# Will this change to a Trainium2 kernel pass its check?

The kernel runs 3 model parts in a row (gptneo, yuan, nllbd) on the 8 cores of one Trainium2 chip. It is written with Tile and Bass and kept as a source tree under src/, which a build step joins into one file. The check builds it, runs it in the instruction-level simulator with the race detector on, and compares the outputs with a reference. The source before the change passes.

## The change

~~~diff
--- a/src/common/arena.py
+++ b/src/common/arena.py
@@ -12,12 +12,14 @@
         ("hidt", [128, 8, 128], BF16), ("part", [128, 8, 256], BF16), ("parts", [128, 8, 256], BF16),
         ("b_up", [1, 1024], BF16),
     )),
+    (B + 40960, 512, (("y0sq", [128, 256], BF16),)),
     (A, 65536, (("kv", [128, 32, 1024], BF16),)),
     (B, 65536, (("kt", [128, 32, 1024], BF16),)),
+    (B, 2048, (("gb3", [6, 1024], BF16),)),
     (D, 24576, (("w_qkv", [128, 3, 8, 512], BF16),)),
     (D, 24576, (
         ("mem", [128, 3, 1024], BF16), ("memt", [128, 8, 384], BF16), ("w_ck", [128, 8, 128], BF16),
-        ("w_cv", [128, 8, 128], BF16), ("kct", [128, 384], BF16), ("vc", [128, 384], BF16), ("gb3f", [128, 6, 8], F32),
+        ("w_cv", [128, 8, 128], BF16), ("kct", [128, 384], BF16), ("vc", [128, 384], BF16),
         ("pick", [8, 8, 128], BF16), ("causal", [128, 128], BF16),
     )),
     (B, 65536, (
@@ -45,16 +47,16 @@
     (E + 24576, END - E - 24576, (
         ("ident", [128, 128], BF16), ("perm", [128, 128], BF16), ("unperm", [128, 128], BF16), ("ones", [1, 128], BF16), ("mhalf", [128, 1], F32),
         ("gb_rows", [32, 128], BF16), ("gb", [128, 32], F32), ("b_down", [1, 256], BF16),
-        ("g_next", [128, 2], BF16), ("g_next32", [128, 2], F32), ("stats", [128, 4, 6], F32), ("mv", [128, 2], F32),
-        ("rstd", [128, 1], F32), ("x_own", [128, 256], BF16), ("y0", [128, 256], BF16), ("y0sq", [128, 256], BF16),
+        ("g_next", [1, 256], BF16), ("turns", [1, 192], BF16), ("g_next32", [128, 2], F32), ("stats", [128, 4, 6], F32), ("mv", [128, 2], F32),
+        ("rstd", [128, 1], F32), ("x_own", [128, 256], BF16), ("y0", [128, 256], BF16),
         ("msg0", [128, 129], F32), ("msgs0", [128, 8, 129], F32), ("y0_all", [128, 8, 256], BF16),
-        ("w_o", [128, 16, 256], BF16), ("cos", [128, 128], BF16), ("sin", [128, 64], BF16),
+        ("w_o", [128, 16, 256], BF16), ("cos", [128, 128], F32), ("sin", [128, 64], F32),
         ("ms", [128, 1], F32), ("rs", [128, 1], F32), ("q16", [128, 256], BF16), ("v16", [128, 256], BF16),
         ("s_new", [128, 2], F32), ("p_new", [128, 2], F32), ("shift", [128, 2], F32), ("sum", [128, 2], F32), ("tot", [128, 2], F32),
         ("of8", [128, 8], F32), ("mask", [128, 128], F32), ("inv0", [128, 128], BF16), ("inv1", [128, 128], BF16),
         ("diag0", [128, 128], BF16), ("diag1", [128, 128], BF16),
         ("mixt", [128, 256], BF16), ("mixes", [128, 8, 256], BF16), ("y1", [128, 256], BF16),
-        ("gb3", [128, 6, 8], BF16), ("own3", [7, 128], BF16), ("wide3", [2, 1024], BF16), ("up3", [4, 128], BF16),
+        ("gb3f", [128, 6, 8], F32), ("own3", [7, 128], BF16), ("wide3", [2, 1024], BF16), ("up3", [4, 128], BF16),
     )),
 )
 def spots():
--- a/src/common/names.py
+++ b/src/common/names.py
@@ -4,7 +4,7 @@
 RING, LOAD = 8, 16
 SEMAPHORES = (
     *(f"ring{i}" for i in range(RING)),
-    "boot", "mask", "rows", "small", "cos", "sent",
+    "boot", "mask", "rows", "small", "cos", "vec_pe", "vec_dve", "sent",
     "n1_dve", "n1_pe", "n1_act", "up_pe", "up_act", "down_pe", "down_act", "down_dve",
     "sum_pe", "sum_act", "sum_dve",
     "got_parts", "got_y0t", "got_y0",
--- /dev/null
+++ b/src/common/vectors.py
@@ -0,0 +1,6 @@
+def columns(k, out, row, step, i):
+    n = row.shape[0]
+    return k.pe.matmul(out, row[:, i::step], k.at["ident"][0:n, 0:n])
+def spread(k, out, row):
+    return k.pe.matmul(out, k.at["ones"][:, :], row)
+
--- a/src/gptneo/config.py
+++ b/src/gptneo/config.py
@@ -4,8 +4,9 @@
 EPS = 1e-05
 X_LOADS = 0
 UP_LOADS = 2
-DOWN_LOADS = 18
-END_LOADS = 34
+END_UP = 18
+DOWN_LOADS = END_UP + 12
+END_LOADS = 46
 SHARDS = {
     "gptneo_w_up": (None, ("core_a", "core_b", "hbm")),
     "gptneo_b_up": (("core_a", "core_b", "hbm"),),
--- a/src/gptneo/finish.py
+++ b/src/gptneo/finish.py
@@ -1,6 +1,5 @@
 from src.common import exchange
 from src.common.names import ACT, BF16, OP
-from src.gptneo.load import SMALL
 def emit(k):
     at, sem = k.at, k.sem
     acc = k.bank[4][:, 0:256]
@@ -17,13 +16,12 @@
         at["y0sq"][:, :], at["y0"][:, :], ACT.Square, accum_out=at["msg0"][:, 128:129]
     ).then_inc(sem["sum_act"], 1)
     k.pe.wait_ge(sem["sum_dve"], 1)
+    k.pe.wait_ge(sem["vec_dve"], 4)
     for i in range(2):
         k.pe.transpose(
             k.bank16(5)[:, i * 128 : i * 128 + 128], at["y0"][:, i::2], at["ident"][:, :]
         ).then_inc(sem["sum_pe"], 1)
-    k.dve.wait_ge(sem["small"], 16 * SMALL)
-    k.dve.tensor_copy(at["g_next32"][:, :], at["g_next"][:, :]).then_inc(sem["sum_dve"], 1)
-    k.dve.wait_ge(sem["sum_dve"], 2)
+    k.dve.wait_ge(sem["vec_dve"], 3)
     k.dve.wait_ge(sem["sum_pe"], 3)
     for i in range(2):
         k.dve.tensor_scalar(
@@ -31,6 +29,6 @@
             at["g_next32"][:, i : i + 1], None, op0=OP.mult,
         ).then_inc(sem["sum_dve"], 1)
     k.pool.wait_ge(sem["sum_act"], 1)
-    k.pool.wait_ge(sem["sum_dve"], 4)
+    k.pool.wait_ge(sem["sum_dve"], 3)
     exchange.gather(k, at["msgs0"][:, :, :], at["msg0"][:, :], "got_y0t")
 
--- a/src/gptneo/load.py
+++ b/src/gptneo/load.py
@@ -1,13 +1,14 @@
 from concourse import bass
 from src.gptneo import config
 SMALL = 4
-def loads(k):
-    x, halves = k.ins["gptneo_x"][:, :], (slice(0, 1024), slice(1024, 2048))
-    up = k.ins["gptneo_w_up"][:, :].rearrange("(t p) n -> p t n", p=128)
-    down = k.ins["gptneo_w_down"][:, :].rearrange("(t p) n -> p t n", p=128)
-    out = [(k.at["x"][:, c], x[:, c], None) for c in halves]
-    out += [(k.at["w_up"][:, t, :], up[:, t, :], None) for t in range(16)]
-    return out + [(k.at["w_down"][:, j, c], down[:, j, c], None) for j in range(8) for c in halves]
+HALVES = slice(0, 1024), slice(1024, 2048)
+def up(k):
+    x, w = k.ins["gptneo_x"][:, :], k.ins["gptneo_w_up"][:, :].rearrange("(t p) n -> p t n", p=128)
+    out = [(k.at["x"][:, c], x[:, c], None) for c in HALVES]
+    return out + [(k.at["w_up"][:, t, :], w[:, t, :], None) for t in range(16)]
+def down(k):
+    w = k.ins["gptneo_w_down"][:, :].rearrange("(t p) n -> p t n", p=128)
+    return [(k.at["w_down"][:, j, c], w[:, j, c], None) for j in range(8) for c in HALVES]
 def rows(k):
     g, b = k.ins["gptneo_g_m"][:], k.ins["gptneo_b_m"][:]
     return [
@@ -20,7 +21,7 @@
     return [
         (k.at["b_up"][:, :], k.ins["gptneo_b_up"][:].unsqueeze(0)),
         (k.at["b_down"][:, :], k.ins["gptneo_b_down"][:].unsqueeze(0)),
-        (k.at["g_next"][:, :], k.ins["yuan_g_a"][:].rearrange("(p i) -> p i", i=2)),
+        (k.at["g_next"][:, :], k.ins["yuan_g_a"][:].unsqueeze(0)),
         (k.at["x_own"][:, :], x),
     ]
 
--- a/src/nllbd/load.py
+++ b/src/nllbd/load.py
@@ -3,8 +3,7 @@
     vec = lambda n: k.ins[f"nllbd_{n}"][:]
     out = []
     for u, n in enumerate(config.NORMS):
-        out.append((k.at["gb3"][:, 2 * u, :], vec(f"g_{n}").rearrange("(p t) -> p t", t=8)))
-        out.append((k.at["gb3"][:, 2 * u + 1, :], vec(f"b_{n}").rearrange("(p t) -> p t", t=8)))
+        out += [(k.at["gb3"][2 * u + i : 2 * u + i + 1, :], vec(f"{c}_{n}").unsqueeze(0)) for i, c in enumerate("gb")]
     out += [(k.at["own3"][i : i + 1, :], vec(n).unsqueeze(0)) for i, n in enumerate(config.OWN)]
     out += [(k.at["wide3"][i : i + 1, :], vec(n).unsqueeze(0)) for i, n in enumerate(config.WIDE)]
     return out + [(k.at["up3"][:, :], vec("b_up").rearrange("(j n) -> j n", n=128))]
--- a/src/nllbd/memory.py
+++ b/src/nllbd/memory.py
@@ -1,12 +1,10 @@
 from src.common import bias, pe
 from src.common.names import ACT, LOAD, RING
 from src.nllbd import config
-from src.nllbd.load import SMALL
 def emit(k):
     at, sem = k.at, k.sem
     for i in range(config.MEM_LOADS, config.MEM_LOADS + 5):
         k.pe.wait_ge(sem[f"ring{i % RING}"], LOAD * (i // RING + 1))
-    k.pe.wait_ge(sem["small3"], 16 * SMALL)
     k.pe.wait_ge(sem["pick"], 1)
     k.pe.wait_ge(sem["soft_act0"], 2)
     k.pe.wait_ge(sem["soft_act1"], 2)
@@ -41,6 +39,4 @@
     k.act.activation(at["kct"][:, :], keys, ACT.Copy).then_inc(sem["mem_act"], 1)
     k.dve.wait_ge(sem["mem_pe"], 5)
     k.dve.tensor_copy(at["vc"][:, :], k.bank[5][:, 0:384]).then_inc(sem["mem_dve"], 1)
-    k.dve.wait_ge(sem["small3"], 16 * SMALL)
-    k.dve.tensor_copy(at["gb3f"][:, :, :], at["gb3"][:, :, :]).then_inc(sem["mem_dve"], 1)
 
--- a/src/nllbd/norm.py
+++ b/src/nllbd/norm.py
@@ -12,9 +12,9 @@
         tiles = [at["h3"][:, t::8] for t in range(4 * half, 4 * half + 4)]
         pe.transposes(k, 6 + half, tiles).then_inc(sem["ln_pe"], 1)
     k.act.wait_ge(sem["ln_pe"], 2 * u + 1)
-    k.act.wait_ge(sem["mem_dve"], 3)
+    k.act.wait_ge(sem["vec_dve"], 4)
     k.dve.wait_ge(sem["ln_pe"], 2 * u + 2)
-    k.dve.wait_ge(sem["mem_dve"], 3)
+    k.dve.wait_ge(sem["vec_dve"], 4)
     for t in range(8):
         out, tile = at["ht3"][:, t, :], k.bank16(6 + t // 4)[:, t % 4 * 128 : t % 4 * 128 + 128]
         gain, shift = at["gb3f"][:, 2 * u, t : t + 1], at["gb3f"][:, 2 * u + 1, t : t + 1]
--- /dev/null
+++ b/src/nllbd/vectors.py
@@ -0,0 +1,14 @@
+from src.common import vectors
+from src.nllbd.load import SMALL
+def emit(k):
+    at, sem = k.at, k.sem
+    k.pe.wait_ge(sem["small3"], 16 * SMALL)
+    k.pe.wait_ge(sem["up_act"], 1)
+    for t in range(8):
+        mm = vectors.columns(k, k.bank[4][:, 256 + 6 * t : 262 + 6 * t], at["gb3"], 8, t)
+    mm.then_inc(sem["vec_pe"], 1)
+    k.dve.wait_ge(sem["vec_pe"], 2)
+    k.dve.tensor_copy(
+        at["gb3f"][:, :, :], k.bank[4][:, 256:304].rearrange("p (t u) -> p u t", u=6)
+    ).then_inc(sem["vec_dve"], 1)
+
--- a/src/schedule.py
+++ b/src/schedule.py
@@ -5,7 +5,8 @@
 from src.nllbd import finish as nllbd_finish
 from src.nllbd import load as nllbd_load
 from src.nllbd import norm as nllbd_norm
-from src.yuan import keys, output, project, rotate, scores, soft, values
+from src.nllbd import vectors as nllbd_vectors
+from src.yuan import keys, output, project, rotate, scores, soft, values, vectors
 from src.yuan import load as yuan_load
 def store(k):
     flat = [k.at[f"y{i}_all"][:, :, :].rearrange("p a c -> p (a c)") for i in range(3)]
@@ -17,7 +18,7 @@
 def gptneo_layer(k):
     stream.batch(k, "rows", load.rows(k), k.act)
     stream.batch(k, "small", load.small(k), k.act)
-    loads = load.loads(k) + yuan_load.projections(k) + yuan_load.keys(k) + nllbd_load.memory(k)
+    loads = load.up(k) + yuan_load.projections(k) + load.down(k) + yuan_load.keys(k) + nllbd_load.memory(k)
     stream.feed(k, 0, loads + yuan_load.values(k) + nllbd_load.loads(k))
     consts.make(k)
     norm.emit(k)
@@ -26,6 +27,8 @@
     consts.later(k)
     up.emit(k)
     down.emit(k)
+    vectors.emit(k)
+    nllbd_vectors.emit(k)
     finish.emit(k)
 def yuan_layer(k):
     project.emit(k)
--- a/src/yuan/config.py
+++ b/src/yuan/config.py
@@ -1,9 +1,9 @@
-from src.gptneo.config import END_LOADS as FIRST
+from src.gptneo.config import END_LOADS as FIRST, END_UP
 WIDTH, HEADS, DEPTH, PAST = 2048, 2, 128, 128
 COLS = WIDTH // 8
 EPS, SCALE = 1e-06, 0.088388348
-W_LOADS = FIRST
-KEY_LOADS = FIRST + 12
+W_LOADS = END_UP
+KEY_LOADS = FIRST
 END_KEYS = KEY_LOADS + 32
 VALUE_LOADS = END_KEYS + 5
 END_LOADS = VALUE_LOADS + 32
--- a/src/yuan/load.py
+++ b/src/yuan/load.py
@@ -9,16 +9,13 @@
     return out
 def keys(k):
     past = k.ins["yuan_k_past"][:, :, :, :]
-    return [(k.at["kv"][:, n, :], block(past, n), ("up_pe", 2) if n < 16 else ("down_pe", 4)) for n in range(32)]
+    return [(k.at["kv"][:, n, :], block(past, n), None if n else ("got_y0t", 16)) for n in range(32)]
 def values(k):
     past = k.ins["yuan_v_past"][:, :, :, :]
     return [(k.at["kv"][:, n, :], block(past, n), ("kt_pe", n + 1)) for n in range(32)]
 def small(k):
-    return [
-        (k.at["cos"][:, 0:64], k.ins["yuan_cos"][0:1, :].partition_broadcast(128)),
-        (k.at["cos"][:, 64:128], k.ins["yuan_cos"][0:1, :].partition_broadcast(128)),
-        (k.at["sin"][:, :], k.ins["yuan_sin"][0:1, :].partition_broadcast(128)),
-    ]
+    cos, sin = k.ins["yuan_cos"][0:1, :], k.ins["yuan_sin"][0:1, :]
+    return [(k.at["turns"][:, 64 * i : 64 * i + 64], src) for i, src in enumerate((cos, cos, sin))]
 def w_o(k):
     src = k.ins["yuan_w_o"][:, :].rearrange("(t p) n -> p t n", p=128)
     return [(k.at["w_o"][:, t : t + 4, :], src[:, t : t + 4, :]) for t in (0, 4, 8, 12)]
--- a/src/yuan/rotate.py
+++ b/src/yuan/rotate.py
@@ -16,7 +16,7 @@
 def emit(k):
     at, sem, d = k.at, k.sem, k.sem["rot_dve"]
     split = lambda name: at[name][:, :].rearrange("p (h t e) -> p h t e", h=2, t=2)
-    k.dve.wait_ge(sem["cos"], 48)
+    k.dve.wait_ge(sem["vec_dve"], 3)
     k.dve.wait_ge(sem["rms"], 3)
     k.dve.wait_ge(sem["qkv_pe"], 1)
     products(k, k.bank[3], at["turn1"][:, :].rearrange("p (h e) -> p h e", h=2), split("turn2"))
--- /dev/null
+++ b/src/yuan/vectors.py
@@ -0,0 +1,16 @@
+from src.common import vectors
+from src.gptneo.load import SMALL
+def emit(k):
+    at, sem = k.at, k.sem
+    k.pe.wait_ge(sem["small"], 16 * SMALL)
+    k.pe.wait_ge(sem["cos"], 48)
+    k.pe.wait_ge(sem["up_act"], 2)
+    vectors.spread(k, k.bank[5][:, 0:192], at["turns"][:, :])
+    for i in range(2):
+        mm = vectors.columns(k, k.bank[5][:, 192 + i : 193 + i], at["g_next"], 2, i)
+    mm.then_inc(sem["vec_pe"], 1)
+    k.dve.wait_ge(sem["vec_pe"], 1)
+    k.dve.tensor_copy(at["cos"][:, :], k.bank[5][:, 0:128]).then_inc(sem["vec_dve"], 1)
+    k.dve.tensor_copy(at["sin"][:, :], k.bank[5][:, 128:192]).then_inc(sem["vec_dve"], 1)
+    k.dve.tensor_copy(at["g_next32"][:, :], k.bank[5][:, 192:194]).then_inc(sem["vec_dve"], 1)
+
~~~

## Review

The change moves small vectors onto one-row loads and PE matmuls, and reorders the weight loads. Question: how does src/common/arena.py place the regions A, B, D, E and which tiles share them?

~~~text
$ cat -n src/common/arena.py | sed -n '1,80p'
1	from math import prod
2	from src.common.names import BF16, F32
3	BASE, END = 16512, 229344
4	A = BASE
5	B = A + 65536
6	D = B + 65536
7	E = D + 24576
8	LANES = (
9	    (A, 65536, (("w_up", [128, 16, 1024], BF16), ("w_down", [128, 8, 2048], BF16))),
10	    (B + 40960, 24576, (
11	        ("x", [128, 2048], BF16), ("h", [128, 2048], BF16), ("ht", [128, 16, 128], BF16),
12	        ("hidt", [128, 8, 128], BF16), ("part", [128, 8, 256], BF16), ("parts", [128, 8, 256], BF16),
13	        ("b_up", [1, 1024], BF16),
14	    )),
15	    (A, 65536, (("kv", [128, 32, 1024], BF16),)),
16	    (B, 65536, (("kt", [128, 32, 1024], BF16),)),
17	    (D, 24576, (("w_qkv", [128, 3, 8, 512], BF16),)),
18	    (D, 24576, (
19	        ("mem", [128, 3, 1024], BF16), ("memt", [128, 8, 384], BF16), ("w_ck", [128, 8, 128], BF16),
20	        ("w_cv", [128, 8, 128], BF16), ("kct", [128, 384], BF16), ("vc", [128, 384], BF16), ("gb3f", [128, 6, 8], F32),
21	        ("pick", [8, 8, 128], BF16), ("causal", [128, 128], BF16),
22	    )),
23	    (B, 65536, (
24	        ("w_att", [128, 4, 8, 128], BF16), ("w_out", [128, 2, 8, 1024], BF16), ("w_up3", [128, 8, 512], BF16),
25	        ("w_down3", [128, 4, 1024], BF16),
26	    )),
27	    (A, 65536, (
28	        ("h3", [128, 1024], BF16), ("ht3", [128, 8, 128], BF16), ("stats3", [128, 2, 6], F32), ("mv3", [128, 2], F32),
29	        ("rstd3", [128, 1], F32), ("qkt", [128, 256], BF16), ("qct", [128, 128], BF16), ("v3", [128, 128], BF16),
30	        ("p3", [128, 2, 384], F32), ("pn3", [128, 2, 384], BF16), ("pt3", [128, 2, 384], BF16), ("shift3", [128, 2], F32),
31	        ("tot3", [128, 2], F32), ("mixt3", [128, 128], BF16), ("mixtc", [128, 128], BF16), ("x2", [128, 1024], F32),
32	        ("x3", [128, 1024], F32), ("hidt3", [128, 512], BF16), ("part3", [128, 8, 128], BF16), ("x3_own", [128, 128], F32),
33	        ("y2", [128, 128], BF16),
34	    )),
35	    (E, 8192, (*((f"turn{i}", [128, 256], F32) for i in (1, 2, 3, 4)),)),
36	    (E, 8192, (
37	        ("p0", [128, 128, 8], BF16), ("p1", [128, 128, 8], BF16), ("pd0", [128, 8, 128], BF16), ("pd1", [128, 8, 128], BF16),
38	    )),
39	    (E, 8192, (("y1_all", [128, 8, 256], BF16),)),
40	    (E + 8192, 16384, (("spread", [128, 8, 1024], BF16),)),
41	    (E + 8192, 16384, (
42	        ("mixes3", [128, 8, 128], BF16), ("mixesc", [128, 8, 128], BF16), ("parts3", [128, 8, 128], BF16),
43	        ("y2_all", [128, 8, 128], BF16),
44	    )),
45	    (E + 24576, END - E - 24576, (
46	        ("ident", [128, 128], BF16), ("perm", [128, 128], BF16), ("unperm", [128, 128], BF16), ("ones", [1, 128], BF16), ("mhalf", [128, 1], F32),
47	        ("gb_rows", [32, 128], BF16), ("gb", [128, 32], F32), ("b_down", [1, 256], BF16),
48	        ("g_next", [128, 2], BF16), ("g_next32", [128, 2], F32), ("stats", [128, 4, 6], F32), ("mv", [128, 2], F32),
49	        ("rstd", [128, 1], F32), ("x_own", [128, 256], BF16), ("y0", [128, 256], BF16), ("y0sq", [128, 256], BF16),
50	        ("msg0", [128, 129], F32), ("msgs0", [128, 8, 129], F32), ("y0_all", [128, 8, 256], BF16),
51	        ("w_o", [128, 16, 256], BF16), ("cos", [128, 128], BF16), ("sin", [128, 64], BF16),
52	        ("ms", [128, 1], F32), ("rs", [128, 1], F32), ("q16", [128, 256], BF16), ("v16", [128, 256], BF16),
53	        ("s_new", [128, 2], F32), ("p_new", [128, 2], F32), ("shift", [128, 2], F32), ("sum", [128, 2], F32), ("tot", [128, 2], F32),
54	        ("of8", [128, 8], F32), ("mask", [128, 128], F32), ("inv0", [128, 128], BF16), ("inv1", [128, 128], BF16),
55	        ("diag0", [128, 128], BF16), ("diag1", [128, 128], BF16),
56	        ("mixt", [128, 256], BF16), ("mixes", [128, 8, 256], BF16), ("y1", [128, 256], BF16),
57	        ("gb3", [128, 6, 8], BF16), ("own3", [7, 128], BF16), ("wide3", [2, 1024], BF16), ("up3", [4, 128], BF16),
58	    )),
59	)
60	def spots():
61	    out = {}
62	    for base, room, tensors in LANES:
63	        at = base
64	        for name, shape, dtype in tensors:
65	            out[name] = (at, shape, dtype)
66	            at += -(-prod(shape[1:]) * (4 if dtype == F32 else 2) // 32) * 32
67	        assert at <= base + room, (tensors[0][0], at - base, room)
68	    return out
69	def place(nc, name, offset, shape, dtype):
70	    return nc.alloc_sbuf_tensor_at(name, shape, dtype, offset=offset)
~~~

src/common/arena.py lines 3-69 show fixed offsets: y0sq at B + 40960 would lie on x and on a slice of kt, gb3 at B on kt, and kv lies on w_up and w_down. Hazards named: those overlaps, the got_y0t guard for kv, bank 4 and 5 reuse, vec_dve counts, ring order. Question: what does schedule order on each core?

~~~text
$ cat -n src/schedule.py | sed -n '1,80p'
1	from src.common import bias, consts, exchange, stream
2	from src.gptneo import down, finish, load, norm, up
3	from src.nllbd import attend, memory, merge, mlp, project as nllbd_project
4	from src.nllbd import config as nllbd
5	from src.nllbd import finish as nllbd_finish
6	from src.nllbd import load as nllbd_load
7	from src.nllbd import norm as nllbd_norm
8	from src.yuan import keys, output, project, rotate, scores, soft, values
9	from src.yuan import load as yuan_load
10	def store(k):
11	    flat = [k.at[f"y{i}_all"][:, :, :].rearrange("p a c -> p (a c)") for i in range(3)]
12	    rows = k.outs[0][:, :].rearrange("(g j i) c -> j g i c", j=4, i=2)
13	    for j in range(4):
14	        k.act.dma_start(rows[j, :, :, :], flat[0][32 * j : 32 * j + 32, :])
15	    k.sp.dma_start(k.outs[2][:, :], flat[2])
16	    k.sp.dma_start(k.outs[1][:, :], flat[1])
17	def gptneo_layer(k):
18	    stream.batch(k, "rows", load.rows(k), k.act)
19	    stream.batch(k, "small", load.small(k), k.act)
20	    loads = load.loads(k) + yuan_load.projections(k) + yuan_load.keys(k) + nllbd_load.memory(k)
21	    stream.feed(k, 0, loads + yuan_load.values(k) + nllbd_load.loads(k))
22	    consts.make(k)
23	    norm.emit(k)
24	    stream.batch(k, "cos", yuan_load.small(k), k.pool)
25	    stream.batch(k, "small3", nllbd_load.small(k), k.pool)
26	    consts.later(k)
27	    up.emit(k)
28	    down.emit(k)
29	    finish.emit(k)
30	def yuan_layer(k):
31	    project.emit(k)
32	    rotate.emit(k)
33	    bias.make(k)
34	    consts.causal(k, nllbd.NEG)
35	    stream.batch(k, "w_o", yuan_load.w_o(k), k.pool)
36	    exchange.gather(k, k.at["y0_all"][:, :, :], k.at["y0"][:, :], "got_y0")
37	    for n in range(34):
38	        if n < 32:
39	            keys.emit(k, n)
40	        if n >= 2:
41	            scores.emit(k, n - 2)
42	        if n == 20:
43	            soft.emit(k, 0)
44	    soft.emit(k, 1)
45	    memory.emit(k)
46	    for h in range(2):
47	        values.emit(k, h)
48	    output.emit(k)
49	def nllbd_layer(k):
50	    at, sem = k.at, k.sem
51	    x = at["y1_all"][:, 0:4, :].rearrange("p a c -> p (a c)")
52	    k.dve.wait_ge(sem["got_y1"], exchange.ALL)
53	    k.pe.wait_ge(sem["got_y1"], exchange.ALL)
54	    k.pe.wait_ge(sem["causal"], 2)
55	    nllbd_norm.emit(k, 0, x)
56	    nllbd_project.own(k)
57	    k.pe.wait_ge(sem["proj_act"], 1)
58	    k.pe.wait_ge(sem["proj_dve"], 1)
59	    attend.emit(k, 0, at["qkt"][:, 0:128], at["qkt"][:, 128:256], [at["v3"]], at["mixt3"][:, :], at["mixes3"][:, :, :], "got_mix3")
60	    merge.emit(k, 0, at["mixes3"], "got_mix3", x, at["x2"])
61	    nllbd_norm.emit(k, 1, at["x2"])
62	    nllbd_project.cross(k)
63	    k.pe.wait_ge(sem["proj_act"], 2)
64	    vc = [at["vc"][:, j * 128 : j * 128 + 128] for j in range(3)]
65	    attend.emit(k, 1, at["qct"][:, :], at["kct"][:, :], vc, at["mixtc"][:, :], at["mixesc"][:, :, :], "got_mixc")
66	    merge.emit(k, 1, at["mixesc"], "got_mixc", at["x2"], at["x3"])
67	    nllbd_finish.own_columns(k)
68	    nllbd_norm.emit(k, 2, at["x3"])
69	    mlp.up(k)
70	    mlp.down(k)
71	    nllbd_finish.emit(k)
72	def run(k):
73	    with k.tc.tile_critical(name="layers"):
74	        gptneo_layer(k)
75	        yuan_layer(k)
76	        nllbd_layer(k)
77	        k.pool.wait_ge(k.sem["sent"], 9 * exchange.SENT)
78	        k.sp.wait_ge(k.sem["got_y0"], exchange.ALL)
79	        k.sp.wait_ge(k.sem["got_y1"], exchange.ALL)
80	        k.sp.wait_ge(k.sem["got_y2"], exchange.ALL)
~~~

Question: which queue issues the ring loads in src/common/stream.py, and what wait does each load take before it starts?

~~~text
$ cat -n src/common/stream.py | sed -n '1,40p'
1	from src.common.names import LOAD, RING
2	AHEAD = 6
3	def feed(k, first, loads):
4	    for i, (dst, src, gate) in enumerate(loads, first):
5	        if gate:
6	            k.sp.wait_ge(k.sem[gate[0]], gate[1])
7	        if i >= AHEAD:
8	            k.sp.wait_ge(k.sem[f"ring{(i - AHEAD) % RING}"], LOAD * ((i - AHEAD) // RING + 1))
9	        k.sp.dma_start(dst, src).then_inc(k.sem[f"ring{i % RING}"], LOAD)
10	def batch(k, sem, loads, engine):
11	    for dst, src in loads:
12	        engine.dma_start(dst, src).then_inc(k.sem[sem], 16)
~~~

src/common/stream.py lines 4-9 issue ring loads on k.sp with gates. The printed diff changes the waits of finish; the file as it stands decides when y0sq is written. Question: which instructions surround the y0sq write, the bank 4 read and the gather in src/gptneo/finish.py?

~~~text
$ cat -n src/gptneo/finish.py | sed -n '1,40p'
1	from src.common import exchange
2	from src.common.names import ACT, BF16, OP
3	from src.gptneo.load import SMALL
4	def emit(k):
5	    at, sem = k.at, k.sem
6	    acc = k.bank[4][:, 0:256]
7	    k.pe.matmul(acc, at["perm"][:, :], at["x_own"][:, :], start=True, stop=False)
8	    k.pe.matmul(acc, at["ones"][:, :], at["b_down"][:, :], start=False, stop=False)
9	    k.pe.wait_ge(sem["got_parts"], exchange.ALL)
10	    for r in range(8):
11	        mm = k.pe.matmul(acc, at["perm"][:, :], at["parts"][:, r, :], start=False, stop=r == 7)
12	    mm.then_inc(sem["sum_pe"], 1)
13	    k.dve.wait_ge(sem["sum_pe"], 1)
14	    k.dve.tensor_copy(at["y0"][:, :], acc).then_inc(sem["sum_dve"], 1)
15	    k.act.wait_ge(sem["sum_dve"], 1)
16	    k.act.activation(
17	        at["y0sq"][:, :], at["y0"][:, :], ACT.Square, accum_out=at["msg0"][:, 128:129]
18	    ).then_inc(sem["sum_act"], 1)
19	    k.pe.wait_ge(sem["sum_dve"], 1)
20	    for i in range(2):
21	        k.pe.transpose(
22	            k.bank16(5)[:, i * 128 : i * 128 + 128], at["y0"][:, i::2], at["ident"][:, :]
23	        ).then_inc(sem["sum_pe"], 1)
24	    k.dve.wait_ge(sem["small"], 16 * SMALL)
25	    k.dve.tensor_copy(at["g_next32"][:, :], at["g_next"][:, :]).then_inc(sem["sum_dve"], 1)
26	    k.dve.wait_ge(sem["sum_dve"], 2)
27	    k.dve.wait_ge(sem["sum_pe"], 3)
28	    for i in range(2):
29	        k.dve.tensor_scalar(
30	            at["msg0"][:, i * 64 : i * 64 + 64].bitcast(BF16), k.bank16(5)[:, i * 128 : i * 128 + 128],
31	            at["g_next32"][:, i : i + 1], None, op0=OP.mult,
32	        ).then_inc(sem["sum_dve"], 1)
33	    k.pool.wait_ge(sem["sum_act"], 1)
34	    k.pool.wait_ge(sem["sum_dve"], 4)
35	    exchange.gather(k, at["msgs0"][:, :, :], at["msg0"][:, :], "got_y0t")
~~~

finish.py line 7 starts an open group in bank 4 beside the new columns 256:304. schedule.py places down between up and finish, and the new vector code would stand right after it. Question: which banks and semaphores does src/gptneo/down.py use, and what stands last on PE, ACT and DVE?

~~~text
$ cat -n src/gptneo/down.py | sed -n '1,60p'
1	from src.common import exchange
2	from src.common.names import ACT, LOAD, RING
3	from src.gptneo import config
4	def emit(k):
5	    at, sem = k.at, k.sem
6	    for j in range(8):
7	        k.pe.wait_ge(sem["up_act"], 1 + j // 4)
8	        for n in range(4):
9	            i = config.DOWN_LOADS + 2 * j + n // 2
10	            if n % 2 == 0:
11	                k.pe.wait_ge(sem[f"ring{i % RING}"], LOAD * (i // RING + 1))
12	            mm = k.pe.matmul(
13	                k.bank[n][:, :], at["hidt"][:, j, :], at["w_down"][:, j, n * 512 : n * 512 + 512],
14	                start=j == 0, stop=j == 7,
15	            )
16	            if j == 7:
17	                mm.then_inc(sem["down_pe"], 1)
18	    for n in range(4):
19	        out = at["part"][:, 2 * n : 2 * n + 2, :].rearrange("p a c -> p (a c)")
20	        if n % 2 == 0:
21	            k.act.wait_ge(sem["down_pe"], n + 1)
22	            k.act.activation(out, k.bank[n][:, :], ACT.Copy).then_inc(sem["down_act"], 1)
23	        else:
24	            k.dve.wait_ge(sem["down_pe"], n + 1)
25	            k.dve.tensor_copy(out, k.bank[n][:, :]).then_inc(sem["down_dve"], 1)
26	    k.pool.wait_ge(sem["down_act"], 2)
27	    k.pool.wait_ge(sem["down_dve"], 2)
28	    exchange.scatter(k, at["parts"][:, :, :], at["part"][:, :, :], "got_parts")
~~~

Arena line 11 puts x under the new y0sq. Question: who reads x in src/gptneo/norm.py and with what semaphores does that end?

~~~text
$ cat -n src/gptneo/norm.py | sed -n '1,60p'
1	from src.common import consts, norms
2	from src.common.names import ACT, LOAD, OP
3	from src.gptneo import config
4	def emit(k):
5	    at, sem = k.at, k.sem
6	    for i in range(2):
7	        k.dve.wait_ge(sem[f"ring{i}"], LOAD)
8	    norms.moments(k, at["x"], config.WIDTH, at["stats"], at["mv"], sem["n1_dve"], 0)
9	    norms.rstd(k, at["rstd"][:, :], at["mv"][:, 1:2], config.EPS, sem["n1_dve"], 5)
10	    norms.centre(k, at["h"], at["x"], config.WIDTH, at["mv"], at["rstd"][:, 0:1], sem["n1_dve"], 7, 4)
11	    k.pe.wait_ge(sem["boot"], consts.BOOT)
12	    k.pe.wait_ge(sem["rows"], 32)
13	    k.pe.transpose(k.bank16(4)[:, 0:32], at["gb_rows"][:, :], at["ident"][0:32, 0:32]).then_inc(sem["n1_pe"], 1)
14	    k.dve.wait_ge(sem["n1_pe"], 1)
15	    k.dve.tensor_copy(at["gb"][:, :], k.bank16(4)[:, 0:32]).then_inc(sem["n1_dve"], 1)
16	    for t in range(16):
17	        if t % 4 == 0:
18	            k.pe.wait_ge(sem["n1_dve"], 8 + t // 4)
19	        k.pe.transpose(
20	            k.bank16(t // 4)[:, t % 4 * 128 : t % 4 * 128 + 128], at["h"][:, t * 128 : t * 128 + 128], at["ident"][:, :]
21	        ).then_inc(sem["n1_pe"], 1)
22	    for q in range(4):
23	        if q % 2 == 0:
24	            k.act.wait_ge(sem["n1_dve"], 12)
25	            k.act.wait_ge(sem["n1_pe"], 5 + 4 * q)
26	        else:
27	            k.dve.wait_ge(sem["n1_dve"], 12)
28	            k.dve.wait_ge(sem["n1_pe"], 5 + 4 * q)
29	        for t in range(4 * q, 4 * q + 4):
30	            out, tile = at["ht"][:, t, :], k.bank16(q)[:, t % 4 * 128 : t % 4 * 128 + 128]
31	            gain, bias = at["gb"][:, t : t + 1], at["gb"][:, 16 + t : 17 + t]
32	            if q % 2 == 0:
33	                k.act.activation(out, tile, ACT.Identity, bias=bias, scale=gain).then_inc(sem["n1_act"], 1)
34	            else:
35	                k.dve.tensor_scalar(out, tile, gain, bias, op0=OP.mult, op1=OP.add).then_inc(sem["n1_dve"], 1)
~~~

finish.py line 14 reads acc on DVE while columns 256:304 of bank 4 are a separate slice. Question: do the library's simulator or race detector report collisions in one bank?

~~~text
$ grep -rnE '[Cc]ollision|psum_bank|PSUM bank|same.bank|same PSUM' lib/concourse
(library or docs, not printed)
~~~

The lib grep pointed to lib/concourse/race_detector.pyi line 45: it speaks of two engines that access the same PSUM bank in the same quadrant of 32 partitions. Question: what conditions or exemptions does race_detector.pyi give for that conflict?

~~~text
$ cat -n lib/concourse/race_detector.pyi | sed -n '1,80p'
(library or docs, not printed)
~~~

race_detector.pyi lines 44-46 put PsumBankConflict under RaceCondition and ignore byte overlap. The open pair is the DVE copy of bank 4 columns 256:304 against the PE matmuls at finish.py lines 7-11, which stand before any wait for vec_dve. Question: where does src set up banks, and who else uses sum_dve, mem_dve, g_next32, cos, sin and gb3?

~~~text
$ grep -rnE 'detector|race|k\.bank =|bank16|alloc_psum|"sum_dve"|"mem_dve"|g_next|"cos"|"sin"|gb3' src
src/gptneo/norm.py:13:    k.pe.transpose(k.bank16(4)[:, 0:32], at["gb_rows"][:, :], at["ident"][0:32, 0:32]).then_inc(sem["n1_pe"], 1)
src/gptneo/norm.py:15:    k.dve.tensor_copy(at["gb"][:, :], k.bank16(4)[:, 0:32]).then_inc(sem["n1_dve"], 1)
src/gptneo/norm.py:20:            k.bank16(t // 4)[:, t % 4 * 128 : t % 4 * 128 + 128], at["h"][:, t * 128 : t * 128 + 128], at["ident"][:, :]
src/gptneo/norm.py:30:            out, tile = at["ht"][:, t, :], k.bank16(q)[:, t % 4 * 128 : t % 4 * 128 + 128]
src/gptneo/finish.py:14:    k.dve.tensor_copy(at["y0"][:, :], acc).then_inc(sem["sum_dve"], 1)
src/gptneo/finish.py:15:    k.act.wait_ge(sem["sum_dve"], 1)
src/gptneo/finish.py:19:    k.pe.wait_ge(sem["sum_dve"], 1)
src/gptneo/finish.py:22:            k.bank16(5)[:, i * 128 : i * 128 + 128], at["y0"][:, i::2], at["ident"][:, :]
src/gptneo/finish.py:25:    k.dve.tensor_copy(at["g_next32"][:, :], at["g_next"][:, :]).then_inc(sem["sum_dve"], 1)
src/gptneo/finish.py:26:    k.dve.wait_ge(sem["sum_dve"], 2)
src/gptneo/finish.py:30:            at["msg0"][:, i * 64 : i * 64 + 64].bitcast(BF16), k.bank16(5)[:, i * 128 : i * 128 + 128],
src/gptneo/finish.py:31:            at["g_next32"][:, i : i + 1], None, op0=OP.mult,
src/gptneo/finish.py:32:        ).then_inc(sem["sum_dve"], 1)
src/gptneo/finish.py:34:    k.pool.wait_ge(sem["sum_dve"], 4)
src/gptneo/load.py:23:        (k.at["g_next"][:, :], k.ins["yuan_g_a"][:].rearrange("(p i) -> p i", i=2)),
src/nllbd/norm.py:15:    k.act.wait_ge(sem["mem_dve"], 3)
src/nllbd/norm.py:17:    k.dve.wait_ge(sem["mem_dve"], 3)
src/nllbd/norm.py:19:        out, tile = at["ht3"][:, t, :], k.bank16(6 + t // 4)[:, t % 4 * 128 : t % 4 * 128 + 128]
src/nllbd/norm.py:20:        gain, shift = at["gb3f"][:, 2 * u, t : t + 1], at["gb3f"][:, 2 * u + 1, t : t + 1]
src/nllbd/memory.py:19:        tile = k.bank16(a % 2).rearrange("p (t n) -> p t n", t=8)
src/nllbd/memory.py:22:            k.dve.tensor_copy(out, tile).then_inc(sem["mem_dve"], 1)
src/nllbd/memory.py:27:    k.pe.wait_ge(sem["mem_dve"], 1)
src/nllbd/memory.py:43:    k.dve.tensor_copy(at["vc"][:, :], k.bank[5][:, 0:384]).then_inc(sem["mem_dve"], 1)
src/nllbd/memory.py:45:    k.dve.tensor_copy(at["gb3f"][:, :, :], at["gb3"][:, :, :]).then_inc(sem["mem_dve"], 1)
src/nllbd/attend.py:32:        k.act.activation(at["pt3"][:, h, 0:keys], k.bank16(4 + h)[:, 0:keys], ACT.Copy).then_inc(a, 1)
src/nllbd/load.py:6:        out.append((k.at["gb3"][:, 2 * u, :], vec(f"g_{n}").rearrange("(p t) -> p t", t=8)))
src/nllbd/load.py:7:        out.append((k.at["gb3"][:, 2 * u + 1, :], vec(f"b_{n}").rearrange("(p t) -> p t", t=8)))
src/schedule.py:24:    stream.batch(k, "cos", yuan_load.small(k), k.pool)
src/common/kit.py:10:        self.bank = [tc.nc.alloc_psum_tensor(f"bank{i}", [128, 512], names.F32) for i in range(8)]
src/common/kit.py:12:    def bank16(self, i):
src/common/arena.py:20:        ("w_cv", [128, 8, 128], BF16), ("kct", [128, 384], BF16), ("vc", [128, 384], BF16), ("gb3f", [128, 6, 8], F32),
src/common/arena.py:48:        ("g_next", [128, 2], BF16), ("g_next32", [128, 2], F32), ("stats", [128, 4, 6], F32), ("mv", [128, 2], F32),
src/common/arena.py:51:        ("w_o", [128, 16, 256], BF16), ("cos", [128, 128], BF16), ("sin", [128, 64], BF16),
src/common/arena.py:57:        ("gb3", [128, 6, 8], BF16), ("own3", [7, 128], BF16), ("wide3", [2, 1024], BF16), ("up3", [4, 128], BF16),
src/common/names.py:7:    "boot", "mask", "rows", "small", "cos", "sent",
src/common/names.py:9:    "sum_pe", "sum_act", "sum_dve",
src/common/names.py:14:    "small3", "pick", "causal", "mem_pe", "mem_act", "mem_dve", "ln", "ln_pe", "ln_act", "ln_dve", "proj_pe", "proj_act", "proj_dve",
src/common/pe.py:7:        mm = k.pe.transpose(k.bank16(bank)[:, n * 128 : n * 128 + 128], tile, k.at["ident"][:, :])
src/yuan/rotate.py:6:    cos = at["cos"][:, :].unsqueeze(1).broadcast_to([128, 2, 128])
src/yuan/rotate.py:7:    sin = at["sin"][:, :].unsqueeze(1).broadcast_to([128, 2, 64])
(47 lines in all)
~~~

kit.py line 10 gives bank 4 one 128-row tensor shared by both accesses. The conflict between kt and the new y0sq and gb3 areas depends on when keys writes kt. Question: which waits stand before the kt writes in src/yuan/keys.py?

~~~text
$ cat -n src/yuan/keys.py | sed -n '1,30p'
1	from src.common import pe
2	from src.common.names import ACT, LOAD, RING
3	from src.yuan import config
4	def emit(k, n):
5	    at, sem, i = k.at, k.sem, config.KEY_LOADS + n
6	    k.pe.wait_ge(sem[f"ring{i % RING}"], LOAD * (i // RING + 1))
7	    k.pe.wait_ge(sem["kt_dve" if n % 2 else "kt_act"], n // 2)
8	    tiles = [at["kv"][:, n, r * 128 : r * 128 + 128] for r in range(8)]
9	    pe.transposes(k, 6 + n % 2, tiles).then_inc(sem["kt_pe"], 1)
10	    out = at["kt"][:, n, :].rearrange("p (f r c) -> p f r c", f=8, r=8)
11	    tile = k.bank16(6 + n % 2).rearrange("p (r c f) -> p f r c", f=8, r=8)
12	    if n % 2:
13	        k.dve.wait_ge(sem["kt_pe"], n + 1)
14	        k.dve.tensor_copy(out, tile).then_inc(sem["kt_dve"], 1)
15	    else:
16	        k.act.wait_ge(sem["kt_pe"], n + 1)
17	        k.act.activation(out, tile, ACT.Copy).then_inc(sem["kt_act"], 1)
~~~

The diff sets W_LOADS to 18 and lets the projections precede w_down in the queue. Question: how does src/yuan/project.py wait for w_qkv, now at ring positions 18 to 29?

~~~text
$ cat -n src/yuan/project.py | sed -n '1,40p'
1	from src.common import exchange
2	from src.common.names import ACT, BF16, LOAD, OP, RING
3	from src.yuan import config
4	def emit(k):
5	    at, sem = k.at, k.sem
6	    k.dve.wait_ge(sem["got_y0t"], exchange.ALL)
7	    k.dve.tensor_reduce(at["ms"][:, :], at["msgs0"][:, :, 128], axis=k.x_axis, op=OP.add).then_inc(sem["rms"], 1)
8	    k.dve.wait_ge(sem["rms"], 1)
9	    k.dve.tensor_scalar(
10	        at["ms"][:, :], at["ms"][:, :], 1.0 / config.WIDTH, config.EPS, op0=OP.mult, op1=OP.add
11	    ).then_inc(sem["rms"], 1)
12	    k.pool.wait_ge(sem["rms"], 2)
13	    k.pool.tensor_tensor(at["rs"][:, :], at["ms"][:, :], at["mhalf"][:, :], OP.pow).then_inc(sem["rms"], 1)
14	    k.pe.wait_ge(sem["got_y0t"], exchange.ALL)
15	    for t in range(16):
16	        xt = at["msgs0"][:, t // 2, t % 2 * 64 : t % 2 * 64 + 64].bitcast(BF16)
17	        for c in range(3):
18	            i = config.W_LOADS + 4 * c + t // 4
19	            if t % 4 == 0:
20	                k.pe.wait_ge(sem[f"ring{i % RING}"], LOAD * (i // RING + 1))
21	            w = at["w_qkv"][:, c, t // 2, t % 2 * 256 : t % 2 * 256 + 256]
22	            mm = k.pe.matmul(k.bank[3 + c][:, 0:256], xt, w, start=t == 0, stop=t == 15)
23	            if t == 15:
24	                mm.then_inc(sem["qkv_pe"], 1)
25	    k.act.wait_ge(sem["rms"], 3)
26	    k.act.wait_ge(sem["qkv_pe"], 3)
27	    k.act.activation(at["v16"][:, :], k.bank[5][:, 0:256], ACT.Copy, scale=at["rs"][:, :]).then_inc(sem["qkv_act"], 1)
~~~

project.py lines 18-21 wait on W_LOADS positions, consistent with 18 to 29. Each sender's increment of got_y0t was not seen, so that stays open. Question for the check: does the bank 4 pair fire?

## Verdict

1. The change builds small vectors on PE: columns 0:194 of bank 5, then columns 256:304 of bank 4. DVE copies them out, and vec_dve 4 marks the gb3f copy.
2. Before, gb3f was copied from SBUF in memory.py line 45, so that copy did not touch bank 4; within finish.py DVE read the bank at line 14, after the sum.
3. Now PE reaches finish.py lines 7-11 right after raising vec_pe 2. Lines 7-8 have no wait, and line 9 waits for got_parts, whose local send (down.py lines 26-28) follows DVE copies that precede the gb3f copy. The new vec_dve 4 wait stands only after the sum. Nothing orders the DVE read of 256:304 against the PE writes to 0:256. By race_detector.pyi lines 44-46, accesses of two engines to the same PSUM bank and the same quadrant of 32 partitions are a PsumBankConflict if nothing orders them, whether or not their bytes overlap: this fires.
4. Bank 5: the transposes (finish.py line 22) follow vec_dve 4; closed.
5. y0sq on x: ACT waits for n1_dve 12 (norm.py line 24). kt over gb3: kt_pe follows the PE reads.
6. Ring: w_down at 30-45 precedes the got_y0t gate, so no cycle; project.py line 18 uses W_LOADS.
7. kv over w_down rests on got_y0t 16; the share added by each sender was not seen: open, likely safe.
8. Outcome: an unordered pair on bank 4.

Forecast: data race.

## The check

~~~text
tile_stack_gptneo_yuan_nllbd.py: 39 modules, 1034 lines
E   concourse.bass_interp.WorkerRaceCondition: Worker process crashed during simulation: 1 (exit code 1), 2 (exit code 1), 3 (exit code 1), 4 (exit code 1), 5 (exit code 1), 6 (exit code 1), 7 (exit code 1), 8 (exit code 1)
E   Worker 1 raised bass_rust.PsumBankConflict: PSUM bank conflict (core 0): DVE READ(bank4) and the earlier PE WRITE(bank4) both use PSUM bank 4, partitions 0-31, and nothing orders them: the earlier instruction is PE instruction #198 and engine DVE is only synchronized with PE instructions through #196. Two engines may not access one 2048-byte PSUM bank within the same 32-partition quadrant at the same time, reads included and whether or not their bytes overlap (here partitions 0-127 on PE and 0-127 on DVE): the bank is one single-ported RAM per partition and the hardware does not arbitrate. On trn2 the NEFF runs to completion and NRT reports TRAINIUM_NC_ERROR_TYPE_PSUM_COLLISION (NRT_EXEC_COMPLETED_WITH_ERR, code 1004), a colliding read can return corrupted data and a colliding Activation or DVE write is mostly dropped; measured for every pairing of a PE write, an Activation read or write and a DVE read or write in one block, clean across quadrants and across banks. Order the two with a semaphore wait, or put them on different banks. (neuron-cc's scheduler fences such pairs, in a 
E   Prior Instruction I-910 :  PE Matmult out=[dt.float32@bank4_set:[[512, 128], [1, 256]]] in=[dt.bfloat16@timed_kernel/b_down_162_set:[[256, 1], [1, 256]], dt.bfloat16@timed_kernel/ones_158_set:[[128, 1], [1, 128]]] start_tensor_calc=False stop_tensor_calc=False tile_size=(32, 128) tile_position=(0, 0)  layer=timed_kernel
E   Current Instruction I-908 : DVE TensorCopy wait:S[vec_pe]>=2 out=[dt.float32@timed_kernel/gb3f_195_set:[[48, 128], [1, 48]]] in=[dt.float32@bank4_set+256:[[512, 128], [1, 6], [6, 8]]]  update:S[vec_dve]++1 layer=timed_kernel
E   Prior WRITE AP: PhysicalAccessPattern(ap=[[512, 128], [1, 256]], offset=0, dtype=dt.float32, dynamic_ap_info=None, memref='bank4', memsetref='bank4_set', shape_register=None, bass_ap=None)
E   Current READ AP: PhysicalAccessPattern(ap=[[512, 128], [1, 6], [6, 8]], offset=256, dtype=dt.float32, dynamic_ap_info=None, memref='bank4', memsetref='bank4_set', shape_register=None, bass_ap=None)
E   Prior Instruction Traceback:
E     File "test_sim_stack_gptneo_yuan_nllbd.py", line 1161, in test_tile_stack_gptneo_yuan_nllbd
E       _rtest()
E     File "test_sim_stack_gptneo_yuan_nllbd.py", line 867, in test_tile_stack_gptneo_yuan_nllbd
E       _ret = tile_stack_gptneo_yuan_nllbd_kernel(tc, ins, outs)
E     File "src/main.py:13, in tile_stack_gptneo_yuan_nllbd_kernel
E       schedule__run(k)
E     File "src/schedule.py:77, in schedule__run
E       schedule__gptneo_layer(k)
E     File "src/schedule.py:32, in schedule__gptneo_layer
E       gptneo_finish__emit(k)
E     File "src/gptneo/finish.py:7, in gptneo_finish__emit
E       k.pe.matmul(acc, at["ones"][:, :], at["b_down"][:, :], start=False, stop=False)
E   Current Instruction Traceback:
E     File "test_sim_stack_gptneo_yuan_nllbd.py", line 1161, in test_tile_stack_gptneo_yuan_nllbd
E       _rtest()
E     File "test_sim_stack_gptneo_yuan_nllbd.py", line 867, in test_tile_stack_gptneo_yuan_nllbd
E       _ret = tile_stack_gptneo_yuan_nllbd_kernel(tc, ins, outs)
E     File "src/main.py:13, in tile_stack_gptneo_yuan_nllbd_kernel
E       schedule__run(k)
E     File "src/schedule.py:77, in schedule__run
E       schedule__gptneo_layer(k)
E     File "src/schedule.py:31, in schedule__gptneo_layer
E       nllbd_vectors__emit(k)
E     File "src/nllbd/vectors.py:11, in nllbd_vectors__emit
E       k.dve.tensor_copy(
E   (The other workers' errors are in this exception's `raised`, and on stderr.)
1 failed
~~~

## Finding the cause

The run answered the question: the bank 4 pair fires, DVE I-908 against PE I-910. The message shows DVE synchronized with PE through #196 while the write is #198. Question: does the check pass when PE takes its existing vec_dve 4 wait ahead of the first matmul of the sum?

The message names a PsumBankConflict on bank 4: the DVE TensorCopy at src/nllbd/vectors.py line 11 reads columns 256:304, and the PE matmul of b_down with ones at src/gptneo/finish.py line 7 writes columns 0:256. DVE waits for vec_pe 2, which reaches PE through instruction #196; the matmul is #198. PE goes on from the nllbd columns to the sum without waiting for that copy. The new PE wait for vec_dve 4 stands behind the whole sum, ahead of the transposes into bank 5, so it comes too late for bank 4. The change set this off by putting the gb3 columns into the bank of the sum. For this conflict, the message says, it does not matter whether the bytes overlap.

~~~diff
--- a/src/gptneo/finish.py
+++ b/src/gptneo/finish.py
@@ -3,6 +3,7 @@
 def emit(k):
     at, sem = k.at, k.sem
     acc = k.bank[4][:, 0:256]
+    k.pe.wait_ge(sem["vec_dve"], 4)
     k.pe.matmul(acc, at["perm"][:, :], at["x_own"][:, :], start=True, stop=False)
     k.pe.matmul(acc, at["ones"][:, :], at["b_down"][:, :], start=False, stop=False)
     k.pe.wait_ge(sem["got_parts"], exchange.ALL)
@@ -16,7 +17,6 @@
         at["y0sq"][:, :], at["y0"][:, :], ACT.Square, accum_out=at["msg0"][:, 128:129]
     ).then_inc(sem["sum_act"], 1)
     k.pe.wait_ge(sem["sum_dve"], 1)
-    k.pe.wait_ge(sem["vec_dve"], 4)
     for i in range(2):
         k.pe.transpose(
             k.bank16(5)[:, i * 128 : i * 128 + 128], at["y0"][:, i::2], at["ident"][:, :]
~~~

The check likely passes: PE starts the sum in bank 4 after the gb3f copy, and the same wait still precedes the transposes into bank 5. DVE needs vec_pe 2, raised earlier on PE, so no cycle is expected.

~~~text
tile_stack_gptneo_yuan_nllbd.py: 39 modules, 1034 lines
Relative error of output 0 in the simulator: 2.730e-03
Relative error of output 1 in the simulator: 4.034e-03
Relative error of output 2 in the simulator: 6.542e-03
1 passed
~~~

The fix was run again with one part left out at a time (lines of the changed kernel):
- src/gptneo/finish.py:6: needed; without it: E   concourse.bass_interp.WorkerRaceCondition: Worker process crashed during simulation: 1 (exit code 1), 2 (exit code 1), 3 (exit code 1), 4 (exit code 1), 5 (exit code 1), 6 (exit code 1), 7 (exit c
- src/gptneo/finish.py:19: not needed, the check passes without it.

What is left of the fix, which passes:

~~~diff
--- a/src/gptneo/finish.py
+++ b/src/gptneo/finish.py
@@ -3,6 +3,7 @@
 def emit(k):
     at, sem = k.at, k.sem
     acc = k.bank[4][:, 0:256]
+    k.pe.wait_ge(sem["vec_dve"], 4)
     k.pe.matmul(acc, at["perm"][:, :], at["x_own"][:, :], start=True, stop=False)
     k.pe.matmul(acc, at["ones"][:, :], at["b_down"][:, :], start=False, stop=False)
     k.pe.wait_ge(sem["got_parts"], exchange.ALL)
~~~

## Why

The change makes PE write the gb3 columns into bank 4, columns 256:304, and DVE copy them to gb3f (src/nllbd/vectors.py line 11). PE then goes straight on to the sum in columns 0:256 of the same bank (src/gptneo/finish.py), and its wait for vec_dve 4 stood only behind that sum. The first run raised PsumBankConflict between this DVE read and the b_down matmul: DVE was synchronized with PE through #196, and the matmul was #198. The final patch adds nothing but a PE wait for vec_dve 4 ahead of the sum, and with it the check passes. In these runs, a DVE read and PE writes at disjoint columns of bank 4 failed while unordered and held once PE waited for the semaphore of the copy.

Read before the verdict: src/common/arena.py:1-80, src/schedule.py:1-80, src/common/stream.py:1-40, src/gptneo/finish.py:1-40, src/gptneo/down.py:1-60, src/gptneo/norm.py:1-60, lib/concourse/race_detector.pyi:1-80, src/yuan/keys.py:1-30, src/yuan/project.py:1-40.
